# Will this change to a Trainium2 kernel pass its check?

The kernel runs 3 model parts in a row (f5, fnetb, gmlpl) on the 8 cores of one Trainium2 chip. It is written with Tile and Bass and kept as a source tree under src/, which a build step joins into one file. The check builds it, runs it in the instruction-level simulator with the race detector on, and compares the outputs with a reference. The source before the change passes.

## The change

~~~diff
--- a/src/fnetb/ffn.py
+++ b/src/fnetb/ffn.py
@@ -2,7 +2,7 @@
 from src.fnetb.config import HALF_D, KD, KF, MINE
 ALU, ACTF = mybir.AluOpType, mybir.ActivationFunctionType
 def up(nc, arena, s, f, consts, i, marks):
-    bias, hidden = (f.bu0, f.bu1)[i], []
+    bias, hidden = f.bu[i], []
     for g in range(4):
         out = arena.bank(2 + g, 3 * MINE)
         for c in range(3):
--- a/src/fnetb/layer.py
+++ b/src/fnetb/layer.py
@@ -2,10 +2,10 @@
 from src.common.warm import warm
 from src.fnetb import ffn, mix, norm1
 from src.fnetb.config import EPS, WARM_END, WARM_NORM
-def run(nc, arena, s, f, cols, consts, i):
+def run(nc, arena, s, f, cols, consts, i, stream):
     x, x_own = f.x[i], (f.xp, f.x2)[i]
     norm = Norm(nc, s, EPS, f.stats[:, :, :], f.mv[:, :], f.rstd[:, :], consts.minus_half[:, :])
-    turned = mix.over_tokens(nc, arena, s, f, x)
+    turned = mix.over_tokens(nc, arena, s, f, x, stream)
     read = mix.over_features(nc, arena, s, f, x_own, turned, norm)
     warm(nc, arena, consts, 2, WARM_NORM)
     marks, res = norm1.first_norm(nc, arena, s, f, cols, consts, i, norm)
@@ -13,7 +13,7 @@
     ffn.down(nc, arena, s, f, i, hidden, read, res)
     s.up("pe", warm(nc, arena, consts, 2, WARM_END[i]))
     s.keep(x[:, :, :], f.ct[:, :, :, :], f.uT[:, :, :], f.cosd[:, :, :], f.sind[:, :, :], x_own[:, :], f.xT[:, :, :], *f.up[i].all(), *f.down[i].all(),
-           (f.bu0, f.bu1)[i][:, :], f.hT[:, :, :], cols.cols[:, :], consts.all[:, :], consts.ones[:, :], *arena.banks(*range(8)), by="pe act dve")
-    s.keep(f.z[:, :], f.zn[:, :], f.res[:, :], f.stats[:, :, :], f.mv[:, :], f.rstd[:, :], f.nbias[:, :], (f.ga0, f.ga1)[i][:, :], (f.bab0, f.bab1)[i][:, :],
+           f.bu[i][:, :], f.hT[:, :, :], cols.cols[:, :], consts.all[:, :], consts.ones[:, :], *arena.banks(*range(8)), by="pe act dve")
+    s.keep(f.z[:, :], f.zn[:, :], f.res[:, :], f.stats[:, :, :], f.mv[:, :], f.rstd[:, :], f.nbias[:, :], f.ga[:, :], f.bab[:, :],
            consts.minus_half[:, :], by="act dve pool")
 
--- a/src/fnetb/loads.py
+++ b/src/fnetb/loads.py
@@ -9,9 +9,4 @@
 def weights(f, ins, i):
     table = [(dst[:, :, :], chunks(ins["fnetb_" + n])) for n, dst in (("cos_d", f.cosd), ("sin_d", f.sind))] if i == 0 else []
     return table + f.up[i].loads(ins[f"fnetb_w_m{i}up"]) + f.down[i].loads(ins[f"fnetb_w_m{i}down"])
-def vectors(f, ins, i):
-    names = {"ga": "g_a", "ba": "b_a", "gb": "g_b", "bb": "b_b"}
-    out = [(getattr(f, f"{v}{i}")[:, :], ins[f"fnetb_{n}{i}"].partition_broadcast(128)) for v, n in names.items()]
-    out.append((getattr(f, f"bd{i}")[:, :], ins[f"fnetb_b_m{i}down"].partition_broadcast(128)))
-    return out + [((f.bu0, f.bu1)[i][:, :], ins[f"fnetb_b_m{i}up"].unsqueeze(0))]
 
--- a/src/fnetb/mix.py
+++ b/src/fnetb/mix.py
@@ -1,13 +1,15 @@
 from concourse import mybir
 from src.fnetb.config import HALF_D, KD, MINE, SLOTS
 ALU = mybir.AluOpType
-def over_tokens(nc, arena, s, f, x):
+def over_tokens(nc, arena, s, f, x, stream):
     marks = []
     for k in range(KD):
         out = arena.bank(k, 2 * MINE)
         for j in range(SLOTS):
             last = nc.tensor.matmul(out, x[:, j, k * 128 : (k + 1) * 128], f.ct[:, j, :, :], start=j == 0, stop=j == SLOTS - 1)
         done = s.up("pe", last)
+        if k == 0:
+            stream.step(nc.tensor)
         if k % 2:
             s.wait(nc.vector, done)
             marks.append(s.up("dve", nc.vector.tensor_copy(f.uT[:, k, :], out)))
--- a/src/fnetb/norm1.py
+++ b/src/fnetb/norm1.py
@@ -23,8 +23,7 @@
             else:
                 s.wait(nc.scalar, turned)
                 marks.append(s.up("act", nc.scalar.activation(f.xT[:, k, :], src, ACTF.Identity, bias=b, scale=g)))
-    ga, bab = (f.ga0, f.ga1)[i], (f.bab0, f.bab1)[i]
     s.wait(nc.gpsimd, *scaled)
-    s.wait(nc.gpsimd, s.up("pool", nc.gpsimd.tensor_tensor(f.res[:, :], f.zn[:, :], ga[:, :], ALU.mult)))
-    return marks, s.up("pool", nc.gpsimd.tensor_tensor(f.res[:, :], f.res[:, :], bab[:, :], ALU.add))
+    s.wait(nc.gpsimd, s.up("pool", nc.gpsimd.tensor_tensor(f.res[:, :], f.zn[:, :], f.ga[:, :], ALU.mult)))
+    return marks, s.up("pool", nc.gpsimd.tensor_tensor(f.res[:, :], f.res[:, :], f.bab[:, :], ALU.add))
 
--- a/src/fnetb/norm2.py
+++ b/src/fnetb/norm2.py
@@ -2,23 +2,24 @@
 from src.common.norm import Norm
 from src.fnetb.config import EPS, HALF_D
 ALU = mybir.AluOpType
-def second_norm(nc, s, f, consts, i, out16):
+def second_norm(nc, s, f, consts, i, out16, stream):
     norm = Norm(nc, s, EPS, f.stats2[:, :, :], f.mv2[:, :], f.rstd2[:, :], consts.minus_half[:, :])
     for h in range(2):
         at = slice(h * HALF_D, (h + 1) * HALF_D)
         s.wait(nc.vector, s.up("dve", nc.vector.tensor_tensor(f.z[:, at], f.z[:, at], f.recv[h][:, :], ALU.add)))
         norm.part(h, f.z[:, at])
+        if h == 1:
+            stream.step(nc.vector)
     norm.finish()
-    gb, bb = (f.gb0, f.gb1)[i], (f.bb0, f.bb1)[i]
     s.wait(nc.vector, norm.ready)
     for h in range(2):
         at = slice(h * HALF_D, (h + 1) * HALF_D)
-        s.wait(nc.vector, s.up("dve", nc.vector.scalar_tensor_tensor(f.z[:, at], f.z[:, at], f.mv2[:, 0:1], gb[:, at], ALU.subtract, ALU.mult)))
-        last = s.up("dve", nc.vector.scalar_tensor_tensor(out16[:, at], f.z[:, at], f.rstd2[:, :], bb[:, at], ALU.mult, ALU.add), *((out16,) if i == 0 else ()))
-    s.keep(f.recv[0][:, :], f.recv[1][:, :], f.stats2[:, :, :], f.mv2[:, :], f.rstd2[:, :], consts.minus_half[:, :], f.z[:, :], gb[:, :], bb[:, :], by="dve pool")
+        s.wait(nc.vector, s.up("dve", nc.vector.scalar_tensor_tensor(f.z[:, at], f.z[:, at], f.mv2[:, 0:1], f.gb[:, at], ALU.subtract, ALU.mult)))
+        last = s.up("dve", nc.vector.scalar_tensor_tensor(out16[:, at], f.z[:, at], f.rstd2[:, :], f.bb[:, at], ALU.mult, ALU.add), *((out16,) if i == 0 else ()))
+    s.keep(f.recv[0][:, :], f.recv[1][:, :], f.stats2[:, :, :], f.mv2[:, :], f.rstd2[:, :], consts.minus_half[:, :], f.z[:, :], f.gb[:, :], f.bb[:, :], by="dve pool")
     if i == 0:
         s.wait(nc.gpsimd, last)
         s.wait(nc.gpsimd, s.up("pool", nc.gpsimd.tensor_scalar(f.x2[:, :], f.z[:, :], f.rstd2[:, :], None, ALU.mult)))
-        s.up("pool", nc.gpsimd.tensor_tensor(f.x2[:, :], f.x2[:, :], bb[:, :], ALU.add), f.x2[:, :])
+        s.up("pool", nc.gpsimd.tensor_tensor(f.x2[:, :], f.x2[:, :], f.bb[:, :], ALU.add), f.x2[:, :])
     return last
 
--- a/src/fnetb/plan.py
+++ b/src/fnetb/plan.py
@@ -11,16 +11,15 @@
         self.up = [Cols(arena, region, f"fn_up{i}", [128, KD, HALF_FF], 2) for i, region in enumerate((first, second))]
         self.down = [Rows(arena, region, f"fn_down{i}", [128, KF, D], 2) for i, region in enumerate((first, second))]
         lay(Region(*zones["fnet"]), ct_rows=([128, 2, SLOTS * 128], BF16), ct_turn=([128, 2, SLOTS, 128], BF16))
-        rows = {f"{v}{i}": ([128, D], BF16) for i in (0, 1) for v in ("ga", "ba", "gb", "bb", "bd")}
-        lay(Region(*zones["proj"]), **rows)
+        lay(Region(*zones["proj"]), rows=([1, 5 * D], BF16), ga=([128, D], BF16), gb=([128, D], BF16), bb=([128, D], BF16))
         lay(Region(*zones["act"]), x0=([128, SLOTS, D], BF16), uT=([128, KD, 2 * MINE], BF16), z=([128, D], F32), zn=([128, D], BF16),
             xT=([128, KD, MINE], BF16), hT=([128, KF, MINE], BF16), part0=([128, HALF_D], BF16), part1=([128, HALF_D], BF16),
             recv0=([128, HALF_D], BF16), recv1=([128, HALF_D], BF16), res=([128, D], F32))
-        lay(Region(*zones["front"]), bu0=([1, HALF_FF], BF16), bu1=([1, HALF_FF], BF16), x2=([128, D], F32), bab0=([128, D], F32), bab1=([128, D], F32),
+        lay(Region(*zones["front"]), bu0=([1, HALF_FF], BF16), bu1=([1, HALF_FF], BF16), x2=([128, D], F32), bab=([128, D], F32), spare=([128, D], F32),
             nx16=([128, D], BF16), xp=([128, D], BF16), x1=([128, SLOTS, D], BF16))
         lay(Region(*zones["small"]), stats=([128, 2, 6], F32), mv=([128, 2], F32), rstd=([128, 1], F32), nbias=([128, 1], F32),
             stats2=([128, 2, 6], F32), mv2=([128, 2], F32), rstd2=([128, 1], F32))
         self.ct = arena.place("fn_ct", zones["ct"][0], [128, SLOTS, 2, MINE], BF16)
-        self.x = (self.x0, self.x1)
+        self.x, self.bu = (self.x0, self.x1), (self.bu0, self.bu1)
         self.part, self.recv = (self.part0, self.part1), (self.recv0, self.recv1)
 
--- /dev/null
+++ b/src/fnetb/vectors.py
@@ -0,0 +1,21 @@
+from src.fnetb.config import D, HALF_D
+ROWS = ("g_a", "b_a", "b_down", "g_b", "b_b")
+def load(f, ins, i):
+    names = [f"fnetb_b_m{i}down" if r == "b_down" else f"fnetb_{r}{i}" for r in ROWS]
+    rows = [(f.rows[:, n * D : (n + 1) * D], ins[name].unsqueeze(0)) for n, name in enumerate(names)]
+    return rows + [(f.bu[i][:, :], ins[f"fnetb_b_m{i}up"].unsqueeze(0))]
+def spread(nc, arena, s, f, consts):
+    read = []
+    for n, (dst, parts) in enumerate(((f.ga, (0,)), (f.bab, (1, 2)), (f.gb, (3,)), (f.bb, (4,)))):
+        pair = 2 + 2 * (n % 2)
+        if n >= 2:
+            s.wait(nc.tensor, read[n - 2])
+        for h in range(2):
+            for part in parts:
+                at = part * D + h * HALF_D
+                last = nc.tensor.matmul(arena.bank(pair + h, HALF_D), consts.ones[0:1, :], f.rows[:, at : at + HALF_D], start=part == parts[0], stop=part == parts[-1])
+        s.wait(nc.scalar, s.up("pe", last))
+        src = arena.psum[pair // 2][:, :].rearrange("p (h c) -> p h c", h=2)[:, :, 0:HALF_D]
+        read.append(s.up("act", nc.scalar.copy(dst[:, :].rearrange("p (h c) -> p h c", h=2), src), dst[:, :]))
+    s.keep(f.rows[:, :], consts.ones[:, :], *arena.banks(2, 4), by="pe act")
+
--- a/src/schedule.py
+++ b/src/schedule.py
@@ -9,7 +9,7 @@
 from src.f5.config import BLOCK, CORES, D, FF, OWN
 from src.f5.plan import Buffers
 from src.fnetb import layer as fnet
-from src.fnetb import loads, norm2
+from src.fnetb import loads, norm2, vectors
 from src.fnetb.plan import Buffers as FnetBuffers
 from src.gmlpl import gate, total
 from src.gmlpl import norm as gm_norm
@@ -41,18 +41,16 @@
         at += n
 def blocks_of(out, rows, n):
     return [(out[256 * (n - 1 - k) : 256 * (n - k), :].rearrange("(c i) d -> c i d", i=BLOCK), rows[:, BLOCK * k : BLOCK * (k + 1), :]) for k in range(n)]
-def gmlp_loads(nc, stream, g, ins, pid):
+def gmlp_loads(stream, g, ins, me):
     w = ins["gmlpl_w_in0"]
-    nc.gpsimd.dma_start(out=g.w_v[:, :, :], in_=chunks(w[:, bass.ds(pid * MINE + 3072, MINE)]))
-    nc.gpsimd.dma_start(out=g.w_u[:, :, :], in_=chunks(w[:, bass.ds(pid * MINE, MINE)]))
-    nc.gpsimd.dma_start(out=g.bv[:, :], in_=ins["gmlpl_b_in0"][bass.ds(pid * MINE + 3072, MINE)].unsqueeze(0))
     wp = ins["gmlpl_w_pos0"].rearrange("(c u q) t -> u c q t", c=8, u=2)
     bp = ins["gmlpl_b_pos0"].rearrange("(c u q) o -> o u c q", c=8, u=2)
-    stream.load([(g.w_out[:, :, :], chunks(ins["gmlpl_w_out0"]))])
-    stream.load([(g.wp_rows[:, u, :], wp[u]) for u in range(2)])
-    stream.load([(g.bpos[:, u * 128 : (u + 1) * 128], bp[:, u]) for u in range(2)])
+    stream.together([(g.wp_rows[:, u, :], wp[u]) for u in range(2)])
+    stream.load([(g.w_v[:, :, :], chunks(w[:, bass.ds(me * MINE + 3072, MINE)])), (g.w_u[:, :, :], chunks(w[:, bass.ds(me * MINE, MINE)]))])
+    stream.load([(g.bv[:, :], ins["gmlpl_b_in0"][bass.ds(me * MINE + 3072, MINE)].unsqueeze(0))])
     stream.load([(dst[:, :], ins["gmlpl_" + n].partition_broadcast(128)) for n, dst in (("g_s0", g.gs), ("b_s0", g.bs))])
-    stream.load([(g.bout[:, :], ins["gmlpl_b_out0"].unsqueeze(0))])
+    stream.together([(g.bpos[:, u * 128 : (u + 1) * 128], bp[:, u]) for u in range(2)])
+    stream.load([(g.w_out[:, :, :], chunks(ins["gmlpl_w_out0"])), (g.bout[:, :], ins["gmlpl_b_out0"].unsqueeze(0))])
 def run(tc, ins, outs):
     nc = tc.nc
     ins = {k: v[(slice(None),) * len(v.shape)] for k, v in ins.items()}
@@ -70,8 +68,8 @@
     scratch = nc.dram_tensor("gate_rows", [48, 128], F32)
     y0 = nc.dram_tensor("y0_rows", [CORES, OWN, D], BF16)
     y1 = nc.dram_tensor("y1_rows", [CORES, 64, 768], BF16)
-    pid = nc.gpsimd.partition_id()
     me = nc.sync.partition_id()
+    weights = [loads.weights(f, ins, i) for i in range(2)]
     with tc.manual_schedule(engines=set(ORDERED)):
         first_loads(stream, b, f, early, cols, consts, ins, nc, me)
         with open_to(tc, b.mod[:, :, :]) as cc:
@@ -86,44 +84,49 @@
             f5_rows(stream, b, ins)
             modulate.gates(nc, b, scratch)
             stream.hold()
-            stream.load(b.w_down.loads(ins["f5_w_down"]) + loads.weights(f, ins, 0)[0:1])
+            stream.load(b.w_down.loads(ins["f5_w_down"]) + weights[0][0:1])
             with sections.open("attention", "pe act dve") as s:
                 attention.attend(nc, arena, b, consts, s)
             scatter_columns(cc, b.mixR, b.mixT)
         with open_to(tc, f.x0[:, :, :], f.xp[64:, :], y0[:, :, :], sems=3) as cc:
             with sections.open("tail", "pe act dve pool") as s:
                 tail.run(nc, arena, s, b, consts, stream)
+            stream.together(vectors.load(f, ins, 0))
             to_sibling(tc, cc, [(f.xp[64:, :], b.y[0:64, 0:768])], 1)
             share_tokens(cc, f.x0, b.y[0:64, 0:768], block=True)
             to_first(tc, cc, lambda r: y0[r, :, :], b.y[:, :], 2)
-        nc.gpsimd.tensor_copy(f.xp[0:64, :], b.y[0:64, 0:768])
-        stream.load(loads.weights(f, ins, 0)[1:4])
-        stream.load(loads.vectors(f, ins, 0))
-        stream.load(loads.weights(f, ins, 0)[4:])
-        nc.gpsimd.tensor_tensor(f.bab0[:, :], f.ba0[:, :], f.bd0[:, :], mybir.AluOpType.add)
-        stream.load(loads.weights(f, ins, 1))
-        stream.load(loads.vectors(f, ins, 1))
+        nc.vector.tensor_copy(f.xp[0:64, :], b.y[0:64, 0:768])
+        with sections.open("vectors0", "pe act") as s:
+            vectors.spread(nc, arena, s, f, consts)
+        stream.together(vectors.load(f, ins, 1)[:5])
+        stream.hold()
+        stream.load(weights[0][1:])
+        stream.hold(2)
+        stream.load(weights[1][0:1])
         for i in range(2):
             with open_to(tc, f.recv0[:, :], f.recv1[:, :], sems=2, tied=False) as cc:
                 with sections.open(f"fnet{i}", "pe act dve pool") as s:
-                    fnet.run(nc, arena, s, f, cols, consts, i)
+                    fnet.run(nc, arena, s, f, cols, consts, i, stream)
                 for h in range(2):
                     to_sibling(tc, cc, [(f.recv[h][0:64, :], f.part[h][64:, :]), (f.recv[h][64:, :], f.part[h][0:64, :])], h)
             if i == 0:
                 with open_to(tc, f.x1[:, :, :]) as cc:
                     with sections.open("between", "dve pool") as s:
-                        norm2.second_norm(nc, s, f, consts, 0, f.nx16[:, :])
+                        norm2.second_norm(nc, s, f, consts, 0, f.nx16[:, :], stream)
                     share_tokens(cc, f.x1, f.nx16[0:64, :])
-                nc.gpsimd.tensor_tensor(f.bab1[:, :], f.ba1[:, :], f.bd1[:, :], mybir.AluOpType.add)
-                gmlp_loads(nc, stream, g, ins, pid)
+                with sections.open("vectors1", "pe act") as s:
+                    vectors.spread(nc, arena, s, f, consts)
+                stream.hold()
+                stream.load(weights[1][1:])
+                gmlp_loads(stream, g, ins, me)
                 stored_by_first(tc, blocks_of(outs[0], y0, 3))
-                with sections.open("wpos", "pe dve pool") as s:
-                    gm_tables.token_weights(nc, arena, s, g, consts, 7)
         with open_to(tc, g.xall[:, :, :], y1[:, :, :], sems=2) as cc:
             with sections.open("own", "dve pool") as s:
-                gm_norm.own_rows(nc, s, g, consts, norm2.second_norm(nc, s, f, consts, 1, g.xcat[:, 0:768]))
+                gm_norm.own_rows(nc, s, g, consts, norm2.second_norm(nc, s, f, consts, 1, g.xcat[:, 0:768], stream))
             gather_halves(cc, g.xall, g.xn[:, :], block=True)
             to_first(tc, cc, lambda r: y1[r, :, :], g.xcat[0:64, 0:768], 1)
+        with sections.open("wpos", "pe dve pool") as s:
+            gm_tables.token_weights(nc, arena, s, g, consts, 7)
         with open_to(tc, g.vall[:, :, :]) as cc:
             with sections.open("project", "pe act dve") as s:
                 gm_project.run(nc, arena, s, g, cols, consts)
~~~

## Review

The change replaces broadcast vector loads with one-row loads spread by matmul, adds stream.step, stream.hold(2) and stream.together calls, and moves the wpos section. The question here is which files make up src and where the stream class is likely defined.

~~~text
$ wc -l src/*
    1 src/NAME
  206 src/build.py
   33 src/common/arena.py
   20 src/common/columns.py
   46 src/common/consts.py
   42 src/common/exchange.py
   24 src/common/norm.py
   26 src/common/pieces.py
   40 src/common/section.py
   28 src/common/stream.py
    5 src/common/warm.py
   85 src/f5/attention.py
    8 src/f5/config.py
   35 src/f5/ffn.py
   42 src/f5/front.py
   29 src/f5/ln1.py
   29 src/f5/modulate.py
   27 src/f5/norm2.py
   30 src/f5/oproj.py
   31 src/f5/plan.py
   97 src/f5/project.py
   24 src/f5/rope.py
   14 src/f5/tail.py
    6 src/fnetb/config.py
   31 src/fnetb/ffn.py
   18 src/fnetb/layer.py
   16 src/fnetb/loads.py
   31 src/fnetb/mix.py
   29 src/fnetb/norm1.py
   23 src/fnetb/norm2.py
   25 src/fnetb/plan.py
   15 src/fnetb/tables.py
    6 src/gmlpl/config.py
   52 src/gmlpl/gate.py
   15 src/gmlpl/norm.py
   16 src/gmlpl/plan.py
   49 src/gmlpl/project.py
   21 src/gmlpl/tables.py
   19 src/gmlpl/total.py
   15 src/main.py
  142 src/schedule.py
 1451 total
~~~

The listing gave src/common/stream.py, 28 lines, as the likely home of the stream class. The question is what step, hold, load and together do, and what each of them waits for.

~~~text
$ cat -n src/common/stream.py | sed -n '1,28p'
1	RING = 8
2	class Stream:
3	    def __init__(self, tc):
4	        self.tc, self.n = tc, 0
5	        self.ring = [tc.alloc_semaphore(f"load_{i}") for i in range(RING)]
6	        self.pace, self.steps = tc.alloc_semaphore("pace"), 0
7	    def load(self, loads, queue=None):
8	        queue = queue or self.tc.nc.sync
9	        for dst, src in loads:
10	            sem = self.ring[self.n % RING]
11	            with self.tc.tile_critical(name=f"load_{self.n}", done={(sem, 16): [dst.tensor.ap()]}):
12	                queue.dma_start(out=dst, in_=src).then_inc(sem, 16)
13	            self.n += 1
14	    def together(self, loads):
15	        sem = self.ring[self.n % RING]
16	        whole = {dst.tensor.name: dst.tensor.ap() for dst, _ in loads}
17	        with self.tc.tile_critical(name=f"load_{self.n}", done={(sem, 16 * len(loads)): list(whole.values())}):
18	            for dst, src in loads:
19	                self.tc.nc.sync.dma_start(out=dst, in_=src).then_inc(sem, 16)
20	        self.n += 1
21	    def step(self, engine):
22	        engine.nop().then_inc(self.pace, 1)
23	        self.steps += 1
24	    def hold(self, ahead=1):
25	        with self.tc.tile_critical(name=f"hold_{self.steps + ahead}", done={}):
26	            self.tc.nc.sync.wait_ge(self.pace, self.steps + ahead)
27	def chunks(w):
28	    return w.rearrange("(k p) n -> p k n", p=128)
~~~

The listing showed 142 lines in src/schedule.py, the file whose order the change alters most. The question is the present order of loads, sections and exchanges in the first 80 lines.

~~~text
$ cat -n src/schedule.py | sed -n '1,80p'
1	from concourse import bass, mybir
2	from src.common.arena import BF16, F32, Arena, Region
3	from src.common.columns import Columns
4	from src.common.consts import Consts
5	from src.common.exchange import gather_columns, gather_halves, open_to, scatter_columns, scatter_rows, share_tokens, stored_by_first, to_first, to_sibling
6	from src.common.section import Sections
7	from src.common.stream import Stream, chunks
8	from src.f5 import attention, front, modulate, project, tail
9	from src.f5.config import BLOCK, CORES, D, FF, OWN
10	from src.f5.plan import Buffers
11	from src.fnetb import layer as fnet
12	from src.fnetb import loads, norm2
13	from src.fnetb.plan import Buffers as FnetBuffers
14	from src.gmlpl import gate, total
15	from src.gmlpl import norm as gm_norm
16	from src.gmlpl import project as gm_project
17	from src.gmlpl import tables as gm_tables
18	from src.gmlpl.config import MINE
19	from src.gmlpl.plan import Buffers as GmlpBuffers
20	ORDERED = (mybir.EngineType.PE, mybir.EngineType.Activation, mybir.EngineType.DVE, mybir.EngineType.Pool, mybir.EngineType.SP)
21	K = 1024
22	ZONES = dict(ffn=(0, 64 * K), fnet=(64 * K, 54 * K), proj=(118 * K, 16 * K), front=(134 * K, 49 * K), f5=(183 * K, 15 * K + 512), small=(198 * K + 512, 512), const=(199 * K, 5 * K), ct=(204 * K, 2 * K), act=(158 * K, 25 * K))
23	def first_loads(stream, b, f, early, cols, consts, ins, nc, me):
24	    x = [(dst, chunks(ins["f5_x"][256 * (2 - i) : 256 * (3 - i), :])) for i, dst in enumerate(b.x.all())]
25	    cs = [(b.cs[:, i, 2 * a : 2 * a + 2, :], chunks(ins["f5_" + n][256 * (2 - a) : 256 * (3 - a), :])) for i, n in enumerate(("cos", "sin")) for a in range(3)]
26	    names = [("b_q", "f5_b_q"), ("b_k", "f5_b_k")] + [(f"{v}_a{i}", f"fnetb_{v}_a{i}") for i in (0, 1) for v in "gb"] + [("g_g", "gmlpl_g_a0"), ("g_b", "gmlpl_b_a0")]
27	    stream.load([*consts.early(nc), x[0]])
28	    stream.together([early.load("cond", ins["f5_cond"][0, :]), early.load("b_mod", ins["f5_b_mod"])])
29	    stream.load([x[1]])
30	    stream.together(cs)
31	    stream.load([*b.w_mod.loads(ins["f5_w_mod"]), x[2]])
32	    stream.together([cols.load(name, ins[src]) for name, src in names] + [cols.load("b_u", ins["gmlpl_b_in0"][bass.ds(me * MINE, MINE)])])
33	    stream.together(loads.token_tables(f, ins, me, 2 * (me // 2) + (me + 1) % 2))
34	    stream.load([(dst[:, :, :], chunks(ins["f5_w_" + n])) for n, dst in (("q", b.wq), ("k", b.wk), ("v", b.wv))])
35	    stream.load([(b.bv[:, :], ins["f5_b_v"].partition_broadcast(128)), *consts.late(nc)])
36	    stream.together([(b.x_own[BLOCK * i : BLOCK * (i + 1), :], ins["f5_x"][bass.ds(me * BLOCK + 256 * (2 - i), BLOCK), :]) for i in range(3)])
37	def f5_rows(stream, b, ins):
38	    at = 0
39	    for w, n in (("b_up", FF), ("b_o", D), ("b_down", D)):
40	        stream.load([(b.rows[:, at : at + n], ins["f5_" + w].unsqueeze(0))])
41	        at += n
42	def blocks_of(out, rows, n):
43	    return [(out[256 * (n - 1 - k) : 256 * (n - k), :].rearrange("(c i) d -> c i d", i=BLOCK), rows[:, BLOCK * k : BLOCK * (k + 1), :]) for k in range(n)]
44	def gmlp_loads(nc, stream, g, ins, pid):
45	    w = ins["gmlpl_w_in0"]
46	    nc.gpsimd.dma_start(out=g.w_v[:, :, :], in_=chunks(w[:, bass.ds(pid * MINE + 3072, MINE)]))
47	    nc.gpsimd.dma_start(out=g.w_u[:, :, :], in_=chunks(w[:, bass.ds(pid * MINE, MINE)]))
48	    nc.gpsimd.dma_start(out=g.bv[:, :], in_=ins["gmlpl_b_in0"][bass.ds(pid * MINE + 3072, MINE)].unsqueeze(0))
49	    wp = ins["gmlpl_w_pos0"].rearrange("(c u q) t -> u c q t", c=8, u=2)
50	    bp = ins["gmlpl_b_pos0"].rearrange("(c u q) o -> o u c q", c=8, u=2)
51	    stream.load([(g.w_out[:, :, :], chunks(ins["gmlpl_w_out0"]))])
52	    stream.load([(g.wp_rows[:, u, :], wp[u]) for u in range(2)])
53	    stream.load([(g.bpos[:, u * 128 : (u + 1) * 128], bp[:, u]) for u in range(2)])
54	    stream.load([(dst[:, :], ins["gmlpl_" + n].partition_broadcast(128)) for n, dst in (("g_s0", g.gs), ("b_s0", g.bs))])
55	    stream.load([(g.bout[:, :], ins["gmlpl_b_out0"].unsqueeze(0))])
56	def run(tc, ins, outs):
57	    nc = tc.nc
58	    ins = {k: v[(slice(None),) * len(v.shape)] for k, v in ins.items()}
59	    outs = [v[:, :] for v in outs]
60	    arena = Arena(nc, 206 * K)
61	    const = Region(*ZONES["const"])
62	    consts = Consts(arena, const)
63	    early = Columns(arena, const, "early", [("cond", 8), ("b_mod", 6)])
64	    parts = [("b_q", 1), ("b_k", 1)] + [(f"{v}_a{i}", 6) for i in (0, 1) for v in "gb"]
65	    cols = Columns(arena, const, "vectors", parts + [("g_g", 8), ("g_b", 8), ("b_u", 3)])
66	    b = Buffers(arena, ZONES)
67	    f = FnetBuffers(arena, ZONES)
68	    g = GmlpBuffers(arena, ZONES, 36 * K)
69	    sections, stream = Sections(tc), Stream(tc)
70	    scratch = nc.dram_tensor("gate_rows", [48, 128], F32)
71	    y0 = nc.dram_tensor("y0_rows", [CORES, OWN, D], BF16)
72	    y1 = nc.dram_tensor("y1_rows", [CORES, 64, 768], BF16)
73	    pid = nc.gpsimd.partition_id()
74	    me = nc.sync.partition_id()
75	    with tc.manual_schedule(engines=set(ORDERED)):
76	        first_loads(stream, b, f, early, cols, consts, ins, nc, me)
77	        with open_to(tc, b.mod[:, :, :]) as cc:
78	            with sections.open("front", "pe act dve pool") as s:
79	                front.run(nc, arena, s, b, f, consts, early, cols)
80	            gather_columns(cc, b.mod, b.mod_own)
~~~

stream.py shows hold waiting on SP for pace to reach steps plus ahead, and step incrementing pace from a given engine's nop. The question is where step and hold are used at present in src.

~~~text
$ grep -rnE 'stream\.|\.step\(|\.hold\(' src
src/schedule.py:27:    stream.load([*consts.early(nc), x[0]])
src/schedule.py:28:    stream.together([early.load("cond", ins["f5_cond"][0, :]), early.load("b_mod", ins["f5_b_mod"])])
src/schedule.py:29:    stream.load([x[1]])
src/schedule.py:30:    stream.together(cs)
src/schedule.py:31:    stream.load([*b.w_mod.loads(ins["f5_w_mod"]), x[2]])
src/schedule.py:32:    stream.together([cols.load(name, ins[src]) for name, src in names] + [cols.load("b_u", ins["gmlpl_b_in0"][bass.ds(me * MINE, MINE)])])
src/schedule.py:33:    stream.together(loads.token_tables(f, ins, me, 2 * (me // 2) + (me + 1) % 2))
src/schedule.py:34:    stream.load([(dst[:, :, :], chunks(ins["f5_w_" + n])) for n, dst in (("q", b.wq), ("k", b.wk), ("v", b.wv))])
src/schedule.py:35:    stream.load([(b.bv[:, :], ins["f5_b_v"].partition_broadcast(128)), *consts.late(nc)])
src/schedule.py:36:    stream.together([(b.x_own[BLOCK * i : BLOCK * (i + 1), :], ins["f5_x"][bass.ds(me * BLOCK + 256 * (2 - i), BLOCK), :]) for i in range(3)])
src/schedule.py:40:        stream.load([(b.rows[:, at : at + n], ins["f5_" + w].unsqueeze(0))])
src/schedule.py:51:    stream.load([(g.w_out[:, :, :], chunks(ins["gmlpl_w_out0"]))])
src/schedule.py:52:    stream.load([(g.wp_rows[:, u, :], wp[u]) for u in range(2)])
src/schedule.py:53:    stream.load([(g.bpos[:, u * 128 : (u + 1) * 128], bp[:, u]) for u in range(2)])
src/schedule.py:54:    stream.load([(dst[:, :], ins["gmlpl_" + n].partition_broadcast(128)) for n, dst in (("g_s0", g.gs), ("b_s0", g.bs))])
src/schedule.py:55:    stream.load([(g.bout[:, :], ins["gmlpl_b_out0"].unsqueeze(0))])
src/schedule.py:82:            stream.hold()
src/schedule.py:83:            stream.load(b.w_o.loads(ins["f5_w_o"]) + b.w_up.loads(ins["f5_w_up"]))
src/schedule.py:88:            stream.hold()
src/schedule.py:89:            stream.load(b.w_down.loads(ins["f5_w_down"]) + loads.weights(f, ins, 0)[0:1])
src/schedule.py:100:        stream.load(loads.weights(f, ins, 0)[1:4])
src/schedule.py:101:        stream.load(loads.vectors(f, ins, 0))
src/schedule.py:102:        stream.load(loads.weights(f, ins, 0)[4:])
src/schedule.py:104:        stream.load(loads.weights(f, ins, 1))
src/schedule.py:105:        stream.load(loads.vectors(f, ins, 1))
src/f5/project.py:12:    stream.step(nc.vector)
src/f5/oproj.py:21:            stream.step(nc.tensor)
~~~

schedule.py line 22 lists the zones, and the change lays new fnetb tiles in proj and front. The question is which f5 tiles lie in those zones.

~~~text
$ cat -n src/f5/plan.py | sed -n '1,31p'
1	from src.common.arena import BF16, F32, Region
2	from src.common.pieces import Cols, Rows
3	from src.f5.config import D, E, FF, KD, KF, KT, OWN, T
4	class Buffers:
5	    def __init__(self, arena, zones):
6	        def lay(region, **tensors):
7	            for name, (shape, dtype) in tensors.items():
8	                setattr(self, name, arena.place("f5_" + name, region.take(shape, dtype), shape, dtype))
9	        def rest(region):
10	            return Region(region.next, region.end - region.next)
11	        region = Region(*zones["ffn"])
12	        self.w_up = Cols(arena, region, "f5_w_up", [128, KD, FF], 4)
13	        self.w_down = Rows(arena, region, "f5_w_down", [128, KF, D], 4)
14	        self.w_o = Rows(arena, Region(*zones["proj"]), "f5_w_o", [128, KD, D], 2)
15	        front = Region(*zones["front"])
16	        lay(front, wq=([128, KD, 128], BF16), wk=([128, KD, 128], BF16), wv=([128, KD, 128], BF16), hT=([128, KD, T], BF16))
17	        region = rest(front)
18	        self.x = Rows(arena, region, "f5_x", [128, KT, D], 3)
19	        self.w_mod = Rows(arena, region, "f5_w_mod", [128, KD, 768], 2)
20	        lay(rest(front), qraw=([128, T], BF16), kraw=([128, T], BF16), rot=([128, T], BF16), rot2=([128, T], BF16),
21	            q0=([128, T], BF16), q1=([128, T], BF16), k0=([128, T], BF16), k1=([128, T], BF16),
22	            v=([128, KT, 2, E + 1], BF16), pT=([128, 2, KT, T // 2], BF16),
23	            mix=([128, KT, 128], BF16), mixT=([128, T], BF16), mixR=([128, KD, OWN], BF16))
24	        lay(rest(front), hidT=([128, KF, OWN], BF16), y=([OWN, D], BF16))
25	        lay(Region(*zones["front"]), rows=([1, FF + 2 * D], BF16), x1=([OWN, D], F32), xn1=([OWN, D], BF16), h2T=([128, KD, OWN], BF16))
26	        lay(Region(zones["fnet"][0] + 4096, 3072), cos2=([128, KT, 128], BF16), sin2=([128, KT, 128], BF16))
27	        lay(Region(*zones["f5"]), cs=([128, 2, KT, 32], BF16), cosT=([128, T], BF16), sinT=([128, T], BF16),
28	            x_own=([OWN, D], BF16), gates=([OWN, 2, D], F32), bv=([128, 128], BF16),
29	            nbias=([128, KT, 1], F32), mod_own=([128, 6], F32), mod=([128, 8, 6], F32), modT=([48, 128], F32),
30	            silu=([128, 8], F32), silu16=([128, 8], BF16), stats=([128, KT, 2, 6], F32), mv=([128, KT, 2], F32),
31	            rstd=([128, KT, 1], F32), negmax16=([128, 2 * KT], BF16), rsum=([128, 3, 1], F32))
~~~

Step is used at f5/project.py line 12 on nc.vector and at f5/oproj.py line 21 on nc.tensor; those are the listed callers. The question is how often oproj's step runs and under what condition, which fixes the pace counts the new holds use.

~~~text
$ cat -n src/f5/oproj.py | sed -n '1,30p'
1	from concourse import mybir
2	from src.common.warm import warm
3	from src.f5.config import D, FF, KD, OWN, WARM_NORM
4	ALU = mybir.AluOpType
5	def rows_times(nc, out, at, lhsT, rhs, n, bias, ones, wait=None):
6	    for k in range(n):
7	        if wait:
8	            wait(k)
9	        nc.tensor.matmul(out, lhsT(k), rhs(k)[:, at], start=k == 0, stop=False)
10	    return nc.tensor.matmul(out, ones[0:1, 0:OWN], bias[:, at], start=False, stop=True)
11	def gated(nc, s, out, psum, gate, add):
12	    s.wait(nc.vector, s.up("dve", nc.vector.tensor_tensor(gate, psum, gate, ALU.mult)))
13	    return s.up("dve", nc.vector.tensor_tensor(out, gate, add, ALU.add))
14	def project_out(nc, arena, s, b, consts, norm, stream):
15	    halves = []
16	    for h in range(2):
17	        at = slice(h * 512, (h + 1) * 512)
18	        out = arena.bank(h, 512, rows=OWN)
19	        halves.append(s.up("pe", rows_times(nc, out, at, lambda k: b.mixR[:, k, :], lambda k: b.w_o[k], KD, b.rows[:, FF : FF + D], consts.ones)))
20	        if h == 0:
21	            stream.step(nc.tensor)
22	    warm(nc, arena, consts, 4, WARM_NORM)
23	    marks = []
24	    for h in range(2):
25	        at = slice(h * 512, (h + 1) * 512)
26	        s.wait(nc.vector, halves[h])
27	        marks.append(gated(nc, s, b.x1[:, at], arena.bank(h, 512, rows=OWN), b.gates[:, 0, at], b.x_own[:, at]))
28	        s.wait(nc.vector, marks[h])
29	        norm.part(h, b.x1[:, at])
30	    return marks
~~~

The change makes over_tokens step on PE after its bank 0. The question is what the config values D, HALF_D, HALF_FF, KD, KF, MINE, SLOTS and the warm numbers are, for sizes and offsets.

~~~text
$ cat -n src/fnetb/config.py | sed -n '1,6p'
1	T, D, FF, LAYERS = 512, 768, 3072, 2
2	MINE, HALF_FF = 128, FF // 2
3	KD, KF, SLOTS = D // 128, HALF_FF // 128, T // MINE
4	EPS = 1e-6
5	HALF_D = D // 2
6	WARM_NORM, WARM_END = 14, (66, 66)
~~~

config.py gave D 768, HALF_FF 1536 and HALF_D 384; oproj.py steps pace once, at h 0. In the change the second vectors.load is cut to its first five entries, while the sixth is f.bu[i]. The hazards are bu1 unwritten, the pace counts and the reuse of rows. The question: who reads f.bu1?

~~~text
$ cat -n src/fnetb/ffn.py | sed -n '1,31p'
1	from concourse import mybir
2	from src.fnetb.config import HALF_D, KD, KF, MINE
3	ALU, ACTF = mybir.AluOpType, mybir.ActivationFunctionType
4	def up(nc, arena, s, f, consts, i, marks):
5	    bias, hidden = (f.bu0, f.bu1)[i], []
6	    for g in range(4):
7	        out = arena.bank(2 + g, 3 * MINE)
8	        for c in range(3):
9	            j, dst = 3 * g + c, out[:, c * MINE : (c + 1) * MINE]
10	            for k in range(KD):
11	                if j == 0:
12	                    s.wait(nc.tensor, marks[k])
13	                nc.tensor.matmul(dst, f.up[i].at(k, j * 128, (j + 1) * 128), f.xT[:, k, :], start=k == 0, stop=False)
14	            last = nc.tensor.matmul(dst, bias[:, j * 128 : (j + 1) * 128], consts.ones[0:1, :], start=False, stop=True)
15	        s.wait(nc.scalar, s.up("pe", last))
16	        gelu = nc.scalar.activation(f.hT[:, 3 * g : 3 * g + 3, :], out.rearrange("p (c t) -> p c t", c=3), ACTF.Gelu_apprx_tanh)
17	        hidden.append(s.up("act", gelu))
18	    return hidden
19	def down(nc, arena, s, f, i, hidden, free, res):
20	    s.wait(nc.tensor, free)
21	    for h in range(2):
22	        at = slice(h * HALF_D, (h + 1) * HALF_D)
23	        out = arena.bank(6 + h, HALF_D)
24	        for j in range(KF):
25	            if h == 0 and j % 3 == 0:
26	                s.wait(nc.tensor, hidden[j // 3])
27	            last = nc.tensor.matmul(out, f.hT[:, j, :], f.down[i][j][:, at], start=j == 0, stop=j == KF - 1)
28	        s.wait(nc.scalar, s.up("pe", last))
29	        sent = s.up("act", nc.scalar.copy(f.part[h][:, :], out), f.part[h][:, :])
30	        s.wait(nc.vector, sent, res)
31	        s.up("dve", nc.vector.tensor_tensor(f.z[:, at], out, f.res[:, at], ALU.add))
~~~

At schedule.py line 105 bu1 is filled by loads.vectors(f, ins, 1), which the change removes. The question is which places in src name bu0 or bu1 or the up bias, and whether another load of bu1 remains.

~~~text
$ grep -rnE '\bbu[01]?\b|"bu|m\{i\}up|m1up|getattr|vectors\(' src
src/main.py:9:        spec[f"fnetb_w_m{i}up"], spec[f"fnetb_b_m{i}up"] = (None, half), (half,)
src/schedule.py:101:        stream.load(loads.vectors(f, ins, 0))
src/schedule.py:105:        stream.load(loads.vectors(f, ins, 1))
src/fnetb/layer.py:16:           (f.bu0, f.bu1)[i][:, :], f.hT[:, :, :], cols.cols[:, :], consts.all[:, :], consts.ones[:, :], *arena.banks(*range(8)), by="pe act dve")
src/fnetb/plan.py:19:        lay(Region(*zones["front"]), bu0=([1, HALF_FF], BF16), bu1=([1, HALF_FF], BF16), x2=([128, D], F32), bab0=([128, D], F32), bab1=([128, D], F32),
src/fnetb/ffn.py:5:    bias, hidden = (f.bu0, f.bu1)[i], []
src/fnetb/loads.py:11:    return table + f.up[i].loads(ins[f"fnetb_w_m{i}up"]) + f.down[i].loads(ins[f"fnetb_w_m{i}down"])
src/fnetb/loads.py:12:def vectors(f, ins, i):
src/fnetb/loads.py:14:    out = [(getattr(f, f"{v}{i}")[:, :], ins[f"fnetb_{n}{i}"].partition_broadcast(128)) for v, n in names.items()]
src/fnetb/loads.py:15:    out.append((getattr(f, f"bd{i}")[:, :], ins[f"fnetb_b_m{i}down"].partition_broadcast(128)))
src/fnetb/loads.py:16:    return out + [((f.bu0, f.bu1)[i][:, :], ins[f"fnetb_b_m{i}up"].unsqueeze(0))]
src/build.py:6:module's names by string (globals(), getattr on a module), assignments to another module's names.
src/build.py:52:            if ours and (n not in self.tree.body or getattr(n, "level", 0)):
src/build.py:85:        at = f"{path_of(self.name)}:{getattr(n, 'lineno', 0)}"
src/build.py:116:            outer = [*a.defaults, *filter(None, a.kw_defaults), *getattr(n, "decorator_list", ())]
src/build.py:117:            outer += [x for x in (*(y.annotation for y in args), getattr(n, "returns", None)) if x]
~~~

The reader of bu1 is ffn.py lines 5 and 14, and its writer in the grep is loads.py line 16, removed without a new load. The question is which library files have a check on reads of unwritten bytes.

~~~text
$ grep -rnE '[Uu]ninitiali[sz]ed|unwritten|never written|semaphore race|read before' lib/concourse
(library or docs, not printed)
~~~

f5/project.py line 12 steps pace on nc.vector. The question is whether that step runs once, which fixes the values 3, 4 and 5 of the new holds.

~~~text
$ cat -n src/f5/project.py | sed -n '1,50p'
1	from concourse import mybir
2	from src.f5 import modulate
3	from src.common.warm import warm
4	from src.f5.config import E, KD, KT, T, WARM_ROPE
5	from src.f5.rope import by_position, by_row
6	ALU, ACTF = mybir.AluOpType, mybir.ActivationFunctionType
7	HALF = T // 2
8	BY_ACT = (1, 4, 6)
9	def hidden(nc, arena, s, b, stream):
10	    ready = modulate.one_plus(nc, s, b)
11	    s.wait(nc.vector, ready)
12	    stream.step(nc.vector)
13	    s.wait(nc.scalar, ready)
14	    mod, marks = modulate.flat(b), []
15	    for k in range(KD):
16	        dst, src = by_position(b.hT[:, k, :]), by_row(arena.bank16(k, T))
17	        shift, scale = mod[:, k : k + 1], mod[:, 8 + k : 9 + k]
18	        if k in BY_ACT:
19	            marks.append(s.up("act", nc.scalar.activation(dst, src, ACTF.Identity, bias=shift, scale=scale)))
20	        else:
21	            marks.append(s.up("dve", nc.vector.tensor_scalar(dst, src, scale, shift, ALU.mult, ALU.add)))
22	    return marks
23	def queries_and_keys(nc, arena, s, b, marks):
24	    s.wait(nc.tensor, *marks[0:4])
25	    done = []
26	    for k in range(KD):
27	        s.wait(nc.tensor, marks[k])
28	        for part in range(2):
29	            for h in range(2):
30	                ins = nc.tensor.matmul(arena.bank(2 * part + h, HALF), (b.wq, b.wk)[part][:, k, :], b.hT[:, k, h * HALF : (h + 1) * HALF], start=k == 0, stop=k == KD - 1)
31	                if k == KD - 1:
32	                    done.append(s.up("pe", ins))
33	    return done
34	def values(nc, arena, s, b, marks, g):
35	    out = arena.bank(6 + g, 384)
36	    s.wait(nc.tensor, marks[6 + g])
37	    for i in range(3):
38	        a = 3 * g + i
39	        for k in range(KD):
40	            last = nc.tensor.matmul(out[:, i * 128 : (i + 1) * 128], b.hT[:, k, a * 128 : (a + 1) * 128], b.wv[:, k, :], start=k == 0, stop=k == KD - 1)
41	    return s.up("pe", last)
42	def keep_values(nc, arena, s, b, marks):
43	    for g in range(2):
44	        dst = b.v[:, 3 * g : 3 * g + 3, :, 0:E]
45	        src = arena.bank(6 + g, 384).rearrange("p (i h e) -> p i h e", i=3, h=2)
46	        bv = b.bv[:, :].rearrange("p (h e) -> p h e", h=2).unsqueeze(1).broadcast_to([128, 3, 2, E])
47	        s.wait(nc.vector, marks[g])
48	        last = s.up("dve", nc.vector.tensor_tensor(dst, src, bv, ALU.add))
49	    return last
50	def raw(nc, arena, s, b, cols, done):
~~~

The grep pointed to bass_interp_rust.pyi lines 453 to 465 for the read check that raises on unwritten or foreign bytes. The question is exactly what that check covers and its default, since bu1 lies on bytes of the f5 front zone.

~~~text
$ cat -n lib/concourse/bass_interp_rust.pyi | sed -n '445,475p'
(library or docs, not printed)
~~~

The stub at lines 461 to 465 describes a setting, True by default: while it is on, reading bytes that are unwritten, or that another tensor wrote last, raises; a run that does not put its data values to the test has it switched off. The verdict asks whether that check stops the changed kernel.

## Verdict

1. The change replaces broadcast vectors by rows spread through PE and ACT, and paces SP loads with new holds.
2. Pace: project.py 12 and oproj.py 21 give 1 and 2; over_tokens of layer 0, second_norm 0 and over_tokens of layer 1 give 3, 4 and 5. The new holds wait for 3, 4 and 5. Each step stands ahead of the reads of the weights behind its hold, so a cycle is unlikely. Step 5 is not seen ordered after the wait for 4, but follows step 4 through nx16 and x1; this is weighed as minor.
3. Memory: rows, ga, gb and bb take 7680 + 3 * 1536 = 12288 bytes of proj's 16384 (schedule.py 22). The keep calls list rows, ga, bab, gb and bb.
4. Weightiest: loads.py 16 and schedule.py 105 loaded bu1. The new vectors.load returns five rows and then f.bu[i], but layer 1 takes [:5]. The grep of src and the change show no other load of bu1.
5. ffn.py 14 still reads bias for layer 1. bu1 lies at bytes 3072 to 6144 of front, under the f5 rows of f5/plan.py 25. With the check of the stub on, as it is by default, reading bytes that another tensor wrote last raises, so this is a bad read.

Forecast: bad read.

## The check

~~~text
tile_stack_f5_fnetb_gmlpl.py: 40 modules, 1305 lines
E   concourse.bass_interp.WorkerFailure: Worker process crashed during simulation: 1 (exit code 1), 2 (exit code 1), 3 (exit code 1), 4 (exit code 1), 5 (exit code 1), 6 (exit code 1), 7 (exit code 1), 8 (exit code 1)
E   Worker 1 raised RuntimeError: Attempt to read data for sbuf tensor timed_kernel/fn_bu1_190 (id: 103) accessed memory that's potentially conflicting with
E     - timed_kernel/f5_rows_139 (debug: Some(OpDebugInfo(OpDebugInfoData { op_name: None, tensorizer_id: None, filename: Some("tile_stack_f5_fnetb_gmlpl.py"), lineno: Some(28), bass_funcname: Some("common_arena__Arena.place"), kernel_name: Some("test_tile_stack_f5_fnetb_gmlpl:timed_kernel"), 
E    [len(self.mem_ids) = 150]
E   caused by RuntimeError: in instruction I-3119: OpDebugInfo(OpDebugInfoData { op_name: None, tensorizer_id: None, filename: Some("tile_stack_f5_fnetb_gmlpl.py"), lineno: Some(825), bass_funcname: Some("fnetb_ffn__up"), kernel_name: Some("test_tile_stack_f5_fnetb_gmlpl:timed_kernel"), 
E   (The other workers' errors are in this exception's `raised`, and on stderr.)
1 failed
~~~

## Finding the cause

All 8 workers crashed; the printed error, of worker 1, names a read of fn_bu1 in fnetb_ffn up, in conflict with f5_rows. The question is where the changed src names vectors.load and bu, and whether any load of bu1 follows the slice.

~~~text
$ grep -rnE 'vectors\.load|\bbu[01]?\b|ROWS|\.bu\[' src
src/gmlpl/norm.py:3:from src.gmlpl.config import EPS, ROWS
src/gmlpl/norm.py:5:    x = g.xcat[0:ROWS, :]
src/gmlpl/norm.py:6:    norm = Norm(nc, s, EPS, g.stats[0:ROWS, :, :], g.mv[0:ROWS, :], g.rstd[0:ROWS, :], consts.minus_half[0:ROWS, :])
src/gmlpl/config.py:4:ROWS = T // 8
src/gmlpl/total.py:1:from src.gmlpl.config import KT, ROWS
src/gmlpl/total.py:4:        pick = consts.eye[0:ROWS, 16 * u : 16 * u + 16]
src/gmlpl/total.py:9:            nc.tensor.matmul(out, pick, g.xcat[0:ROWS, at], start=False, stop=False)
src/gmlpl/plan.py:2:from src.gmlpl.config import D, KD, KF, KT, MINE, ROWS, T
src/gmlpl/plan.py:13:        lay(Region(*zones["fnet"]), xcat=([128, D], BF16), xn=([ROWS, D], BF16), xall=([128, KT, D], BF16), recv0=([128, D], BF16), recv1=([128, D], BF16),
src/schedule.py:94:            stream.together(vectors.load(f, ins, 0))
src/schedule.py:101:        stream.together(vectors.load(f, ins, 1)[:5])
src/fnetb/layer.py:16:           f.bu[i][:, :], f.hT[:, :, :], cols.cols[:, :], consts.all[:, :], consts.ones[:, :], *arena.banks(*range(8)), by="pe act dve")
src/fnetb/plan.py:18:        lay(Region(*zones["front"]), bu0=([1, HALF_FF], BF16), bu1=([1, HALF_FF], BF16), x2=([128, D], F32), bab=([128, D], F32), spare=([128, D], F32),
src/fnetb/plan.py:23:        self.x, self.bu = (self.x0, self.x1), (self.bu0, self.bu1)
src/fnetb/vectors.py:2:ROWS = ("g_a", "b_a", "b_down", "g_b", "b_b")
src/fnetb/vectors.py:4:    names = [f"fnetb_b_m{i}down" if r == "b_down" else f"fnetb_{r}{i}" for r in ROWS]
src/fnetb/vectors.py:6:    return rows + [(f.bu[i][:, :], ins[f"fnetb_b_m{i}up"].unsqueeze(0))]
src/fnetb/ffn.py:5:    bias, hidden = f.bu[i], []
~~~

The grep shows two calls of vectors.load in the changed src, at schedule.py lines 94 and 101, and no load of bu1 elsewhere; line 101 cuts off the sixth entry. The question is whether the kernel passes once that entry is loaded with the five rows.

The message names a read through fn_bu1, in fnetb ffn.up, of bytes that were last written through f5_rows. vectors.load in src/fnetb/vectors.py line 6 returns five rows for f.rows and, as its sixth entry, the load of f.bu[i]. src/schedule.py line 94 takes the whole list for layer 0, but line 101 takes [:5] for layer 1, and the grep of src shows no other load of bu1. The old loads.vectors had loaded it. Layer 1 therefore multiplies bias rows from bu1, at bytes 3072 to 6144 of the front zone, where the f5 rows of f5/plan.py line 25 still lie. The slice on the new line 101 set it off.

~~~diff
--- a/src/schedule.py
+++ b/src/schedule.py
@@ -98,7 +98,7 @@
         nc.vector.tensor_copy(f.xp[0:64, :], b.y[0:64, 0:768])
         with sections.open("vectors0", "pe act") as s:
             vectors.spread(nc, arena, s, f, consts)
-        stream.together(vectors.load(f, ins, 1)[:5])
+        stream.together(vectors.load(f, ins, 1))
         stream.hold()
         stream.load(weights[0][1:])
         stream.hold(2)
~~~

The kernel likely passes: bu1 is written by the same section as the rows of layer 1, well before ffn.up reads it. The remaining risk is the order of pace step 5 against the wait for 4.

~~~text
tile_stack_f5_fnetb_gmlpl.py: 40 modules, 1305 lines
Relative error of output 0 in the simulator: 2.446e-03
Relative error of output 1 in the simulator: 4.562e-03
Relative error of output 2 in the simulator: 6.102e-03
1 passed
~~~

## Why

In the changed src/schedule.py, line 101 loads `vectors.load(f, ins, 1)[:5]`, which drops the sixth entry returned by src/fnetb/vectors.py, the load of `f.bu[1]`. The old `loads.vectors`, which had loaded `bu1`, is removed, and no other load of `bu1` remains. In layer 1, `ffn.up` still reads `bu1` as the bias of its matmuls. Both `bu1` and the f5 `rows` tile are laid in the front zone, and the run of the change stopped with worker 1 naming a read of `fn_bu1` in conflict with `f5_rows`, in `fnetb_ffn__up`. Removing the slice was the single edit before the next run, which passed, so the two runs isolate the cause.

In these versions, layer 1's `ffn.up` failed where no load wrote `bu1`, and held where a load of `bu1` stood ahead of layer 1.

Read before the verdict: src/common/stream.py:1-28, src/schedule.py:1-80, src/f5/plan.py:1-31, src/f5/oproj.py:1-30, src/fnetb/config.py:1-6, src/fnetb/ffn.py:1-31, src/f5/project.py:1-50, lib/concourse/bass_interp_rust.pyi:445-475.
